# Will this change to a Trainium2 kernel pass its check?

The kernel runs 3 model parts in a row (ditl, mixerb, mamba370) on the 8 cores of one Trainium2 chip. It is written with Tile and Bass and kept as a source tree under src/, which a build step joins into one file. The check builds it, runs it in the instruction-level simulator with the race detector on, and compares the outputs with a reference. The source before the change passes.

## The change

~~~diff
--- a/src/ditl/norm2.py
+++ b/src/ditl/norm2.py
@@ -4,12 +4,16 @@
 def statistics(k, c, half, bs):
     g = lambda n: getattr(k.t, n + str(half))
     ownernorm.stats(k, c, g("nss")[:], g("nvar")[:], g("nrs")[:], k.t.blk4[:].rearrange("p q b -> p (q b)"), bs)
-def emit(k, c, half, bs, bt):
-    t, p = k.t, k.pe
+def scaled(k, c, half, bs):
+    t = k.t
     g = lambda n: getattr(t, n + str(half))
     k.dve.wait_ge(*c.rows_norm)
     ownernorm.scaled(k, c, g("x1")[:], g("nrs")[:], t.mrows[:, SCALE2, :], t.mrows[:, SHIFT2, :], g("h2c")[:], g("h2n")[:], bs)
-    p.wait_ge(k.DVE, c.dve)
+    c.h2n = c.dve
+def leave(k, c, half, bt):
+    t, p = k.t, k.pe
+    g = lambda n: getattr(t, n + str(half))
+    p.wait_ge(k.DVE, c.h2n)
     p.wait_ge(*c.bank[bt])
     for f in range(2):
         mm = p.transpose(bf16(k, bt)[:, f * 128:f * 128 + 128], g("h2n")[:, f * 128:f * 128 + 128], t.id[:])
--- a/src/mixerb/token_mix.py
+++ b/src/mixerb/token_mix.py
@@ -4,7 +4,7 @@
 from src.mixerb import config as cfg
 UP_AT = (1, 2, 3)
 PARTS = ((0, 512), (512, 256))
-def emit(k, c, b, x, x_arrival, x_first):
+def emit(k, c, b, x, x_arrival, x_first, between=None):
     t, p, p0, a0 = k.t, k.pe, c.pe, c.act
     wtu, wtd = getattr(t, f"wtu{b}"), getattr(t, f"wtd{b}")
     tile = lambda a, i: a[:].rearrange("p (q i) c -> p i q c", i=2)[:, i]
@@ -39,6 +39,10 @@
         residual()
     p.wait_ge(getattr(k.X, f"th{b}"), exchange.ARRIVED)
     up(0), up(1), up(2)
+    extra = int(between is not None)
+    if between:
+        c.pe = p0 + 3
+        between(k, c)
     if not x_first:
         residual()
     down(0), down(1), down(2)
@@ -47,8 +51,8 @@
         k.act.wait_ge(k.PE, p0 + UP_AT[j])
         col = cfg.PER_BLOCK * b + cfg.BTU + j
         k.act.activation(t.tg[:, j, :], wide(k, 2 * (j % 2), 768), ACT.Gelu_apprx_tanh, bias=t.vcolM[:, col:col + 1]).then_inc(k.ACT, 1)
-    c.pe, c.act = p0 + 7, a0 + 3
-    c.acc = p0 + 6
+    c.pe, c.act = p0 + 7 + extra, a0 + 3
+    c.acc = p0 + 6 + extra
     c.bank[0] = c.bank[1] = (k.ACT, a0 + 3)
     c.bank[2] = c.bank[3] = (k.ACT, a0 + 2)
 
--- a/src/schedule.py
+++ b/src/schedule.py
@@ -104,7 +104,8 @@
     mod.along_rows(k, c, mod.SCALE2, 6)
     c.rows_norm = (k.ACT, c.act)
     norm2.statistics(k, c, 1, 2)
-    norm2.emit(k, c, 1, 2, 5)
+    norm2.scaled(k, c, 1, 2)
+    norm2.leave(k, c, 1, 5)
     attention.prepare(k, c, 0)
     oproj.own_rows(k, c, 0, 5)
     oproj.prepare(k, c, 0, 5, c.pe, c.rows1)
@@ -133,18 +134,18 @@
             mfold.bias(k, c, 0, 5)
             mfold.gain(k, c, 0)
             oproj.owner(k, c, 0, 6)
-            norm2.statistics(k, c, 0, 2)
-            norm2.emit(k, c, 0, 2, 7)
-            finish.prepare(k, c, 0)
-            mfold.token_rows(k, c, 1, 5)
+            warm.spin(k, c, 6, 2)
         else:
             mlp.down(k, c, 0, 0, c.hid0, (2, 3))
             mfold.bias(k, c, 1, 5)
             mfold.gain(k, c, 1)
-        token_mix.emit(k, c, b, full, arrival, x_first=b == 1)
+        token_mix.emit(k, c, b, full, arrival, b == 1, None if b else half0_norm)
         if b == 1:
             exchange.await_credits(k, "rows")
-        warm.spin(k, c, 7, 2)
+        if b == 0:
+            norm2.leave(k, c, 0, 2)
+            mfold.token_rows(k, c, 1, 3)
+        warm.spin(k, c, 3 + 4 * b, 2)
         channel_norm.emit(k, c, b)
         warm.spin(k, c, 2, 2)
         channel_mlp.emit(k, c, b)
@@ -155,6 +156,7 @@
             mlp.down(k, c, 0, 1, c.hid0, (4, 5))
             bfold.vectors(k, c, 2)
             bfold.diagonals(k, c)
+            warm.spin(k, c, 4, 2)
         channel_mlp.owner(k, c, b, 3)
         if b == 0:
             k.pool.wait_ge(k.PE, c.pe)
@@ -164,6 +166,10 @@
         if b == 0:
             channel_mlp.send(k, c, b, full)
     return x
+def half0_norm(k, c):
+    norm2.statistics(k, c, 0, 0)
+    norm2.scaled(k, c, 0, 0)
+    finish.prepare(k, c, 0)
 def while_norm_travels(k, c):
     channel_mlp.send(k, c, 1, k.t.y1f)
 def filler(k, c):
~~~

## Review

The diff moves half 0's norm2 statistics and scaling into token_mix.emit through a new parameter named between, and it renumbers c.pe there. From the token_mix hunks: which PE counts do the function's residual, up, down and gelu steps wait on, and which banks do they write?

~~~text
$ cat -n src/mixerb/token_mix.py | sed -n '1,70p'
1	from src.common import exchange
2	from src.common.kit import ACT, wide
3	from src.common.stream import wait
4	from src.mixerb import config as cfg
5	UP_AT = (1, 2, 3)
6	PARTS = ((0, 512), (512, 256))
7	def emit(k, c, b, x, x_arrival, x_first):
8	    t, p, p0, a0 = k.t, k.pe, c.pe, c.act
9	    wtu, wtd = getattr(t, f"wtu{b}"), getattr(t, f"wtd{b}")
10	    tile = lambda a, i: a[:].rearrange("p (q i) c -> p i q c", i=2)[:, i]
11	    acc = lambda i, c0, n: wide(k, 4 + 2 * i, 768)[:, c0:c0 + n]
12	    def up(j):
13	        if j < 2:
14	            p.wait_ge(*c.bank[2 * j])
15	            p.wait_ge(*c.bank[2 * j + 1])
16	        else:
17	            p.wait_ge(k.ACT, a0 + 1)
18	        for i in range(2):
19	            for c0, n in PARTS:
20	                q = c0 // 256
21	                mm = p.matmul(wide(k, 2 * (j % 2), 768)[:, c0:c0 + n], lhsT=wtu[:, i, j * 128:j * 128 + 128], rhs=tile(t.hA, i)[:, q:q + n // 256, :], start=i == 0, stop=i == 1)
22	        mm.then_inc(k.PE, 1)
23	    def down(j):
24	        p.wait_ge(k.ACT, a0 + 1 + j)
25	        for i in range(2):
26	            for c0, n in PARTS:
27	                mm = p.matmul(acc(i, c0, n), lhsT=wtd[:, j, i * 128:i * 128 + 128], rhs=t.tg[:, j, c0:c0 + n], start=False, stop=j == 2)
28	            if j == 2 or i == 1:
29	                mm.then_inc(k.PE, 1)
30	    def residual():
31	        p.wait_ge(x_arrival, exchange.ARRIVED)
32	        for i in range(2):
33	            for c0, n in PARTS:
34	                q = c0 // 256
35	                p.wait_ge(*c.bank[4 + 2 * i + (c0 > 0)])
36	                p.matmul(acc(i, c0, n), lhsT=t.id[:], rhs=tile(x, i)[:, q:q + n // 256, :], start=True, stop=False)
37	    wait(k, p, cfg.l_tok(b))
38	    if x_first:
39	        residual()
40	    p.wait_ge(getattr(k.X, f"th{b}"), exchange.ARRIVED)
41	    up(0), up(1), up(2)
42	    if not x_first:
43	        residual()
44	    down(0), down(1), down(2)
45	    k.act.wait_ge(k.DVE, c.vcolM)
46	    for j in range(3):
47	        k.act.wait_ge(k.PE, p0 + UP_AT[j])
48	        col = cfg.PER_BLOCK * b + cfg.BTU + j
49	        k.act.activation(t.tg[:, j, :], wide(k, 2 * (j % 2), 768), ACT.Gelu_apprx_tanh, bias=t.vcolM[:, col:col + 1]).then_inc(k.ACT, 1)
50	    c.pe, c.act = p0 + 7, a0 + 3
51	    c.acc = p0 + 6
52	    c.bank[0] = c.bank[1] = (k.ACT, a0 + 3)
53	    c.bank[2] = c.bank[3] = (k.ACT, a0 + 2)
~~~

up(0), up(1), up(2) raise PE to p0+3; up(0) and up(2) write wide(k, 0, 768), and gelu 2 reads that after p0+3. Hazards: statistics with bs=0 overwriting bank 0, extra PE or ACT counts, and engine order. From the diff's ownernorm.stats: which bank, waits and increments does it use?

~~~text
$ cat -n src/common/ownernorm.py | sed -n '1,50p'
1	from src.common.kit import ACT, ALU, f32
2	def squares(k, c, x, sums, scratch):
3	    k.act.wait_ge(k.DVE, c.dve)
4	    k.act.activation(scratch, x, ACT.Square, accum_out=sums[:, 1:2]).then_inc(k.ACT, 1)
5	    k.pool.wait_ge(k.DVE, c.dve)
6	    k.pool.tensor_scalar(sums[:, 2:3], sums[:, 0:1], -1.0, None, ALU.mult).then_inc(k.POOL, 1)
7	    c.act, c.pool = c.act + 1, c.pool + 1
8	    c.squared = (c.act, c.pool)
9	def stats(k, c, sums, var, rs, fold, bank):
10	    n, p = sums.shape[0], k.pe
11	    ps = f32(k, bank, 3, n)
12	    p.wait_ge(*c.bank[bank])
13	    p.matmul(ps, lhsT=k.t.epsr[:, 0:n], rhs=k.t.epsr[:, 128:131], start=True, stop=False)
14	    p.wait_ge(k.ACT, c.squared[0])
15	    p.wait_ge(k.POOL, c.squared[1])
16	    p.matmul(ps, lhsT=fold, rhs=sums, start=False, stop=True).then_inc(k.PE, 1)
17	    k.dve.wait_ge(k.PE, c.pe + 1)
18	    k.dve.tensor_scalar(var, ps[:, 2:3], ps[:, 0:1], ps[:, 1:2], ALU.mult, ALU.add).then_inc(k.DVE, 1)
19	    k.dve.wait_ge(k.DVE, c.dve + 1)
20	    k.dve.tensor_scalar(var, var, 1e-6, None, ALU.max).then_inc(k.DVE, 1)
21	    k.pool.wait_ge(k.DVE, c.dve + 2)
22	    k.pool.tensor_tensor(rs, var, k.t.mhalf[:n, 0:1], ALU.pow).then_inc(k.POOL, 1)
23	    c.dve, c.pe, c.pool = c.dve + 2, c.pe + 1, c.pool + 1
24	    c.rs[bank] = c.pool
25	def scaled(k, c, x, rs, gain, shift, mid, out, bank):
26	    v, d0, n = k.dve, c.dve, x.shape[0]
27	    v.scalar_tensor_tensor(mid, x, f32(k, bank, 1, n), gain, ALU.subtract, ALU.mult).then_inc(k.DVE, 1)
28	    v.wait_ge(k.DVE, d0 + 1)
29	    v.wait_ge(k.POOL, c.rs[bank])
30	    v.scalar_tensor_tensor(out, mid, rs, shift, ALU.mult, ALU.add).then_inc(k.DVE, 1)
31	    c.dve = d0 + 2
32	    c.bank[bank] = (k.DVE, d0 + 1)
~~~

ownernorm.stats opens bank 0 with start=True on PE after up(2), behind c.bank[0]; its one PE increment matches extra, and lines 9 to 32 raise no ACT count. From wide and f32 in those lines: which definitions fix where in PSUM their columns start?

~~~text
$ grep -rnE 'def (wide|f32|bf16)\b|psum|bank\[[^]]*\] *=|\.banks?\b *=' src
src/ditl/norm1.py:47:        c.bank[n] = (k.ACT, c.act)
src/ditl/norm1.py:54:    c.bank[n] = (k.DVE, c.dve)
src/ditl/norm2.py:21:    c.bank[bt] = (k.ACT, c.act)
src/ditl/finish.py:19:    c.bank[bank] = (k.DVE, d0 + 1)
src/ditl/attention.py:63:    c.bank[0:4] = [(k.ACT, a0 + 1 + u) for u in range(4)]
src/ditl/attention.py:69:    c.bank[4], c.bank[7], c.bank[6] = (k.DVE, d0 + C_AT[2]), (k.DVE, d0 + C_AT[3]), (k.DVE, d0 + 14)
src/ditl/attention.py:80:        c.bank[u] = (k.ACT, a0 + 1 + u)
src/ditl/attention.py:117:    c.bank[6] = (k.DVE, c.dve)
src/ditl/qkv.py:13:    c.bank[Q] = (k.DVE, c.qT)
src/ditl/qkv.py:31:    c.bank[K] = (k.ACT, a0 + 1)
src/ditl/qkv.py:52:    c.bank[V] = (k.ACT, c.act)
src/ditl/qkv.py:64:    c.bank[Q] = (k.ACT, c.act)
src/ditl/modulation.py:21:    c.bank[5] = (k.DVE, d0 + 1)
src/ditl/modulation.py:30:    c.bank[bank] = (k.DVE, c.dve)
src/ditl/modulation.py:45:    c.bank[bank] = (k.DVE, c.dve)
src/ditl/modulation.py:82:    c.bank[bank] = (k.ACT, c.act)
src/ditl/oproj.py:24:    c.bank[bank] = (k.DVE, c.dve)
src/ditl/oproj.py:56:    c.bank[bank] = (k.DVE, d0 + 1)
src/mixerb/channel_mlp.py:52:            c.bank[0], c.bank[1] = (k.ACT, c.chT[0][0]), (k.DVE, c.chT[0][1])
src/mixerb/channel_mlp.py:53:            c.bank[2], c.bank[3] = (k.ACT, a0 + 4), (k.DVE, d0 + 1)
src/mixerb/channel_mlp.py:57:    c.bank[4], c.bank[5] = (k.ACT, a0 + 7), (k.ACT, a0 + 8)
src/mixerb/channel_mlp.py:65:    c.bank[bank] = (k.DVE, c.dve)
src/mixerb/fold.py:17:    c.bank[bank] = (k.DVE, d0 + 1)
src/mixerb/fold.py:30:    c.bank[bank] = (k.ACT, c.act)
src/mixerb/fold.py:45:    c.bank[bank] = (k.DVE, c.dve)
src/mixerb/channel_norm.py:40:    c.bank[4] = c.bank[5] = (k.ACT, a0 + 1)
src/mixerb/channel_norm.py:41:    c.bank[6] = c.bank[7] = (k.ACT, a0 + 2)
src/mixerb/token_mix.py:52:    c.bank[0] = c.bank[1] = (k.ACT, a0 + 3)
src/mixerb/token_mix.py:53:    c.bank[2] = c.bank[3] = (k.ACT, a0 + 2)
src/common/kit.py:18:def f32(k, b, n=512, p=128):
src/common/kit.py:20:def bf16(k, b, n=1024, p=128):
src/common/kit.py:22:def wide(k, b, n):
src/common/arena.py:24:    with nc.sbuf_tensor("arena", [128, LIMIT - ORIGIN - 64], mybir.dt.uint8) as _, nc.psum_tensor("banks", [128, 8, 512], F32) as banks:
src/common/ownernorm.py:32:    c.bank[bank] = (k.DVE, d0 + 1)
src/mamba370/mix.py:21:    c.bank[bank] = (k.DVE, c.dve)
src/mamba370/mix.py:41:    c.bank[bank] = (k.DVE, d0 + 1)
src/mamba370/link.py:15:    c.bank[bank] = (k.DVE, c.dve)
src/mamba370/link.py:39:    c.bank[bank] = (k.DVE, c.dve)
src/mamba370/decay.py:25:    c.bank[0] = (k.DVE, c.dve)
src/mamba370/decay.py:43:    c.bank[7] = (k.DVE, d0 + 1)
(46 lines in all)
~~~

kit.py:18 and 22 define f32 and wide, and arena.py:24 makes PSUM 8 banks of 512 F32 columns, but the column starts were not shown. From kit.py:18-22: does f32(k, 0, 3, n) fall inside the columns that wide(k, 0, 768) covers?

~~~text
$ cat -n src/common/kit.py | sed -n '1,40p'
1	from types import SimpleNamespace
2	from concourse import mybir
3	F32, BF16 = mybir.dt.float32, mybir.dt.bfloat16
4	ALU, ACT, AX = mybir.AluOpType, mybir.ActivationFunctionType, mybir.AxisListType
5	HALVES = (1, 0)
6	def open_kit(tc, ins, t, banks, arrivals, gates, credits):
7	    nc = tc.nc
8	    k = SimpleNamespace(tc=tc, nc=nc, ins=ins, t=t, banks=banks, pe=nc.tensor, act=nc.scalar, dve=nc.vector, pool=nc.gpsimd, sp=nc.sync)
9	    for n in ("PE", "ACT", "DVE", "POOL"):
10	        setattr(k, n, tc.alloc_semaphore("count_" + n.lower()))
11	    k.X = SimpleNamespace(**{n: tc.alloc_semaphore("x_" + n, fresh=True) for n in arrivals})
12	    k.L = SimpleNamespace(**{n: tc.alloc_semaphore("l_" + n) for n in gates})
13	    k.C = SimpleNamespace(**{n: tc.alloc_semaphore("c_" + n, fresh=True) for n in credits})
14	    k.D = SimpleNamespace(**{n: tc.alloc_semaphore("d_" + n) for n in credits})
15	    return k
16	def start_counts(k):
17	    return SimpleNamespace(pe=0, act=0, dve=0, pool=0, sent=0, bank=[(k.PE, 0)] * 8, rs=[0] * 8)
18	def f32(k, b, n=512, p=128):
19	    return k.banks[:p, b, :n]
20	def bf16(k, b, n=1024, p=128):
21	    return k.banks[:p, b, :].bitcast(BF16)[:, :n]
22	def wide(k, b, n):
23	    return k.banks[:, b:b + 2, :].rearrange("p b c -> p (b c)")[:, :n]
~~~

The diff's schedule.py hunks place norm2.leave inside the block loop. Which steps come before token_mix.emit there, and in which order?

~~~text
$ cat -n src/schedule.py | sed -n '92,171p'
92	    mod.send(k, c, t.mineB, t.mB, t.vcolB[:, dcfg.BMB:dcfg.BMB + 4], 0, c.mod_read, "modB")
93	def ditl_back(k, c):
94	    bfold.constants(k, c)
95	    oproj.own_rows(k, c, 1, 7)
96	    own = c.pe
97	    qkv.queries(k, c)
98	    mod.gathered(k, c)
99	    warm.spin(k, c, 2, 0)
100	    mod.along_rows(k, c, mod.GATE1, 1)
101	    c.rows1 = (k.ACT, c.act)
102	    oproj.prepare(k, c, 1, 7, own, c.rows1)
103	    oproj.owner(k, c, 1, 4)
104	    mod.along_rows(k, c, mod.SCALE2, 6)
105	    c.rows_norm = (k.ACT, c.act)
106	    norm2.statistics(k, c, 1, 2)
107	    norm2.emit(k, c, 1, 2, 5)
108	    attention.prepare(k, c, 0)
109	    oproj.own_rows(k, c, 0, 5)
110	    oproj.prepare(k, c, 0, 5, c.pe, c.rows1)
111	    mod.along_rows(k, c, mod.GATE2, 6)
112	    c.rows2 = (k.ACT, c.act)
113	    finish.prepare(k, c, 1)
114	    attention.transposes(k, c)
115	    warm.spin(k, c, 5, 5)
116	    mlp.up(k, c, 1, (2, 3))
117	    hid = c.hid
118	    attention.results(k, c, 0)
119	    mlp.down(k, c, 1, 0, hid, (0, 1))
120	    mlp.down(k, c, 1, 1, hid, (4, 5))
121	    mfold.columns(k, c, 6)
122	    mfold.token_rows(k, c, 0, 2)
123	    oproj.project(k, c, 0, 0, 7, (2, 3))
124	    oproj.project(k, c, 0, 1, 7, (2, 3))
125	    finish.emit(k, c, 1, 1)
126	def mixer(k, c):
127	    t = k.t
128	    x, sums, full, arrival = t.y01[:96, :], t.yss1[:96, :], t.y0f1, k.X.y01
129	    for b in mcfg.BLOCKS:
130	        token_norm.emit(k, c, b, x, sums, 3)
131	        if b == 0:
132	            finish.send(k, c, 1)
133	            mfold.bias(k, c, 0, 5)
134	            mfold.gain(k, c, 0)
135	            oproj.owner(k, c, 0, 6)
136	            norm2.statistics(k, c, 0, 2)
137	            norm2.emit(k, c, 0, 2, 7)
138	            finish.prepare(k, c, 0)
139	            mfold.token_rows(k, c, 1, 5)
140	        else:
141	            mlp.down(k, c, 0, 0, c.hid0, (2, 3))
142	            mfold.bias(k, c, 1, 5)
143	            mfold.gain(k, c, 1)
144	        token_mix.emit(k, c, b, full, arrival, x_first=b == 1)
145	        if b == 1:
146	            exchange.await_credits(k, "rows")
147	        warm.spin(k, c, 7, 2)
148	        channel_norm.emit(k, c, b)
149	        warm.spin(k, c, 2, 2)
150	        channel_mlp.emit(k, c, b)
151	        if b == 0:
152	            mlp.up(k, c, 0, (4, 5))
153	            c.hid0 = c.hid
154	        else:
155	            mlp.down(k, c, 0, 1, c.hid0, (4, 5))
156	            bfold.vectors(k, c, 2)
157	            bfold.diagonals(k, c)
158	        channel_mlp.owner(k, c, b, 3)
159	        if b == 0:
160	            k.pool.wait_ge(k.PE, c.pe)
161	            exchange.credit(k, "rows")
162	        x, sums = getattr(t, f"xn{b}")[:], getattr(t, f"xss{b}")[:]
163	        full, arrival = (t.xA, t.y1f)[b], getattr(k.X, f"xn{b}")
164	        if b == 0:
165	            channel_mlp.send(k, c, b, full)
166	    return x
167	def while_norm_travels(k, c):
168	    channel_mlp.send(k, c, 1, k.t.y1f)
169	def filler(k, c):
170	    finish.emit(k, c, 0, 5)
171	    finish.send(k, c, 0)
~~~

kit.py:18-23: f32(k, 0, 3, n) is columns 0 to 2 of bank 0, inside wide(k, 0, 768). schedule.py:130-144 lists the steps before token_mix, though not where c.bank[0] is set. Separately, from half0_norm: does finish.prepare wait or count on ACT ahead of the gelus?

~~~text
$ cat -n src/ditl/finish.py | sed -n '1,45p'
1	from src.common import exchange, ownersum
2	from src.common.kit import ALU, f32
3	from src.ditl.modulation import GATE2, GATE2_BIAS
4	def prepare(k, c, half):
5	    t, v = k.t, k.dve
6	    v.wait_ge(k.DVE, c.dve)
7	    v.wait_ge(*c.rows2)
8	    v.tensor_tensor(getattr(t, f"xb2{half}")[:], getattr(t, f"x1{half}")[:], t.mrows[:, GATE2_BIAS, :], ALU.add).then_inc(k.DVE, 1)
9	    c.dve = c.xb2 = c.dve + 1
10	def emit(k, c, half, bank):
11	    t, v, d0 = k.t, k.dve, c.dve
12	    g = lambda n: getattr(t, n + str(half))
13	    ownersum.emit(k, c, g("recv"), [getattr(k.X, f"rs{half}{s}") for s in "ab"], exchange.ARRIVED, 4, bank)
14	    v.wait_ge(k.PE, c.pe)
15	    v.tensor_tensor(g("x2")[:], f32(k, bank, 256), t.mrows[:, GATE2, :], ALU.mult).then_inc(k.DVE, 1)
16	    v.wait_ge(k.DVE, d0 + 1)
17	    v.scalar_tensor_tensor(g("y0")[:], g("x2")[:], 1.0, g("xb2")[:], ALU.mult, ALU.add, accum_out=g("yss")[:, 0:1]).then_inc(k.DVE, 1)
18	    c.dve = c.y0[half] = d0 + 2
19	    c.bank[bank] = (k.DVE, d0 + 1)
20	def send(k, c, half):
21	    k.pool.wait_ge(k.DVE, c.y0[half])
22	    exchange.spread_rows(k, c, getattr(k.t, f"y0f{half}")[:], getattr(k.t, f"y0{half}")[:], f"y0{half}")
~~~

finish.py:6-9 holds one DVE instruction and no ACT step, so finish.prepare adds nothing ahead of the gelus on ACT. Gelu 0 waits for c.vcolM on DVE, and stats waits on DVE behind up(2). Where are c.vcolM, c.squared and c.h2n set and used?

~~~text
$ grep -rnE 'c\.vcolM|c\.squared|squares\(|c\.h2n|c\.acc\b|def spin|ownernorm\.|\bc\.bank\[0\]|mfold\.|c\.rows_norm' src
src/ditl/norm2.py:6:    ownernorm.stats(k, c, g("nss")[:], g("nvar")[:], g("nrs")[:], k.t.blk4[:].rearrange("p q b -> p (q b)"), bs)
src/ditl/norm2.py:10:    k.dve.wait_ge(*c.rows_norm)
src/ditl/norm2.py:11:    ownernorm.scaled(k, c, g("x1")[:], g("nrs")[:], t.mrows[:, SCALE2, :], t.mrows[:, SHIFT2, :], g("h2c")[:], g("h2n")[:], bs)
src/ditl/oproj.py:57:    ownernorm.squares(k, c, g("x1")[:], g("nss"), g("nsq")[:])
src/mixerb/channel_mlp.py:52:            c.bank[0], c.bank[1] = (k.ACT, c.chT[0][0]), (k.DVE, c.chT[0][1])
src/mixerb/fold.py:16:    c.vcolM = d0 + 3
src/mixerb/fold.py:35:    p.wait_ge(k.DVE, c.vcolM)
src/mixerb/channel_norm.py:10:        v.wait_ge(k.PE, c.acc + i)
src/mixerb/token_norm.py:5:    ownernorm.squares(k, c, x, sums, t.tsq[:])
src/mixerb/token_norm.py:6:    ownernorm.stats(k, c, sums, g("tvar")[:], g("trs")[:], t.blk3[:96].rearrange("p q b -> p (q b)"), bank)
src/mixerb/token_norm.py:8:    ownernorm.scaled(k, c, x, g("trs")[:], t.tgb[:, 2 * b, :], t.tgb[:, 2 * b + 1, :], t.tmid[:], t.th[:], bank)
src/mixerb/token_mix.py:45:    k.act.wait_ge(k.DVE, c.vcolM)
src/mixerb/token_mix.py:51:    c.acc = p0 + 6
src/mixerb/token_mix.py:52:    c.bank[0] = c.bank[1] = (k.ACT, a0 + 3)
src/schedule.py:105:    c.rows_norm = (k.ACT, c.act)
src/schedule.py:121:    mfold.columns(k, c, 6)
src/schedule.py:122:    mfold.token_rows(k, c, 0, 2)
src/schedule.py:133:            mfold.bias(k, c, 0, 5)
src/schedule.py:134:            mfold.gain(k, c, 0)
src/schedule.py:139:            mfold.token_rows(k, c, 1, 5)
src/schedule.py:142:            mfold.bias(k, c, 1, 5)
src/schedule.py:143:            mfold.gain(k, c, 1)
src/common/warm.py:2:def spin(k, c, n, bank):
src/common/ownernorm.py:2:def squares(k, c, x, sums, scratch):
src/common/ownernorm.py:8:    c.squared = (c.act, c.pool)
src/common/ownernorm.py:14:    p.wait_ge(k.ACT, c.squared[0])
src/common/ownernorm.py:15:    p.wait_ge(k.POOL, c.squared[1])
src/mamba370/mix.py:25:def squares(k, c, bank):
src/mamba370/decay.py:17:    p.wait_ge(*c.bank[0])
src/mamba370/decay.py:25:    c.bank[0] = (k.DVE, c.dve)
src/mamba370/decay.py:63:    p.wait_ge(*c.bank[0])
src/mamba370/decay.py:75:    c.bank[0] = (k.DVE, c.dve)
src/mamba370/order.py:67:    mix.squares(k, c, 2)
~~~

c.vcolM is set at fold.py:16, reached through mfold.columns at schedule.py:121, ahead of the mixer; c.squared is set at ownernorm.py:8, called at oproj.py:57; the diff sets c.h2n in norm2.scaled and waits for it in norm2.leave. From oproj.py:57: which ACT count does stats wait on, and can it include a gelu?

~~~text
$ cat -n src/ditl/oproj.py | sed -n '34,60p'
34	    p.wait_ge(k.ACT, a0 + 1)
35	    for n, b in enumerate(banks):
36	        p.wait_ge(*c.bank[b])
37	        p.matmul(f32(k, b), lhsT=g("mixT")[:, i, :], rhs=t.wo[:, n * 512:n * 512 + 512], start=True, stop=True).then_inc(k.PE, 1)
38	    k.act.wait_ge(k.PE, p0 + 2)
39	    k.act.copy(g("opart")[:, i, 0:512], f32(k, banks[0])).then_inc(k.ACT, 1)
40	    k.dve.wait_ge(k.PE, p0 + 3)
41	    k.dve.tensor_copy(g("opart")[:, i, 512:1024], f32(k, banks[1])).then_inc(k.DVE, 1)
42	    c.pe, c.act, c.dve = p0 + 3, a0 + 2, c.dve + 1
43	    c.bank[bt], c.bank[banks[0]], c.bank[banks[1]] = (k.ACT, a0 + 1), (k.ACT, a0 + 2), (k.DVE, c.dve)
44	    k.pool.wait_ge(k.ACT, c.act)
45	    k.pool.wait_ge(k.DVE, c.dve)
46	    exchange.scatter_tile(k, c, g("orecv")[:, i, :], g("opart")[:, i, :], f"mix{half}{'ab'[i]}")
47	def owner(k, c, half, bank):
48	    t, v, d0 = k.t, k.dve, c.dve
49	    g = lambda n: getattr(t, n + str(half))
50	    ownersum.emit(k, c, g("orecv"), [getattr(k.X, f"mix{half}{s}") for s in "ab"], exchange.ARRIVED, 4, bank)
51	    v.wait_ge(k.PE, c.pe)
52	    v.tensor_tensor(g("x1")[:], f32(k, bank, 256), t.mrows[:, GATE1, :], ALU.mult).then_inc(k.DVE, 1)
53	    v.wait_ge(k.DVE, d0 + 1)
54	    v.scalar_tensor_tensor(g("x1")[:], g("x1")[:], 1.0, g("xb")[:], ALU.mult, ALU.add, accum_out=g("nss")[:, 0:1]).then_inc(k.DVE, 1)
55	    c.dve = d0 + 2
56	    c.bank[bank] = (k.DVE, d0 + 1)
57	    ownernorm.squares(k, c, g("x1")[:], g("nss"), g("nsq")[:])
~~~

From wide(k, 0, 768), columns 0 to 511 lie in bank 0, so the columns 0 to 2 that stats writes there are among those that up(2) writes. Does any assignment to c.bank let the wait for bank 0 cover the gelus?

~~~text
$ grep -rnE 'c\.bank\[.*\] *= |c\.bank *=|\.bank\b.* for |\bnss[01]\b|"nss"|\bblk4\b' src
src/ditl/norm1.py:47:        c.bank[n] = (k.ACT, c.act)
src/ditl/norm1.py:54:    c.bank[n] = (k.DVE, c.dve)
src/ditl/norm2.py:6:    ownernorm.stats(k, c, g("nss")[:], g("nvar")[:], g("nrs")[:], k.t.blk4[:].rearrange("p q b -> p (q b)"), bs)
src/ditl/norm2.py:21:    c.bank[bt] = (k.ACT, c.act)
src/ditl/mlp.py:21:    c.bank[banks[0]], c.bank[banks[1]] = (k.ACT, a0 + 3), (k.ACT, a0 + 4)
src/ditl/mlp.py:39:    c.bank[banks[0]], c.bank[banks[1]] = (k.ACT, c.act), (k.DVE, c.dve)
src/ditl/plan.py:20:        ("xb", [128, 256], F32), ("x1", [128, 256], F32), ("xb2", [128, 256], F32), ("nss", [128, 3], F32), ("nsq", [128, 256], BF16),
src/ditl/finish.py:19:    c.bank[bank] = (k.DVE, d0 + 1)
src/ditl/attention.py:63:    c.bank[0:4] = [(k.ACT, a0 + 1 + u) for u in range(4)]
src/ditl/attention.py:69:    c.bank[4], c.bank[7], c.bank[6] = (k.DVE, d0 + C_AT[2]), (k.DVE, d0 + C_AT[3]), (k.DVE, d0 + 14)
src/ditl/attention.py:80:        c.bank[u] = (k.ACT, a0 + 1 + u)
src/ditl/attention.py:101:        c.bank[T_BANK[i]] = (k.DVE, d0 + 2 * i + 1)
src/ditl/attention.py:117:    c.bank[6] = (k.DVE, c.dve)
src/ditl/qkv.py:13:    c.bank[Q] = (k.DVE, c.qT)
src/ditl/qkv.py:31:    c.bank[K] = (k.ACT, a0 + 1)
src/ditl/qkv.py:52:    c.bank[V] = (k.ACT, c.act)
src/ditl/qkv.py:64:    c.bank[Q] = (k.ACT, c.act)
src/ditl/modulation.py:21:    c.bank[5] = (k.DVE, d0 + 1)
src/ditl/modulation.py:30:    c.bank[bank] = (k.DVE, c.dve)
src/ditl/modulation.py:45:    c.bank[bank] = (k.DVE, c.dve)
src/ditl/modulation.py:82:    c.bank[bank] = (k.ACT, c.act)
src/ditl/oproj.py:24:    c.bank[bank] = (k.DVE, c.dve)
src/ditl/oproj.py:43:    c.bank[bt], c.bank[banks[0]], c.bank[banks[1]] = (k.ACT, a0 + 1), (k.ACT, a0 + 2), (k.DVE, c.dve)
src/ditl/oproj.py:54:    v.scalar_tensor_tensor(g("x1")[:], g("x1")[:], 1.0, g("xb")[:], ALU.mult, ALU.add, accum_out=g("nss")[:, 0:1]).then_inc(k.DVE, 1)
src/ditl/oproj.py:56:    c.bank[bank] = (k.DVE, d0 + 1)
src/ditl/oproj.py:57:    ownernorm.squares(k, c, g("x1")[:], g("nss"), g("nsq")[:])
src/mixerb/channel_mlp.py:40:        c.bank[FIRST[i]], c.bank[FIRST[i] + 1] = (k.ACT, a0 + ROWS_AT[i]), (k.DVE, d0 + 2 + i)
src/mixerb/channel_mlp.py:52:            c.bank[0], c.bank[1] = (k.ACT, c.chT[0][0]), (k.DVE, c.chT[0][1])
src/mixerb/channel_mlp.py:53:            c.bank[2], c.bank[3] = (k.ACT, a0 + 4), (k.DVE, d0 + 1)
src/mixerb/channel_mlp.py:57:    c.bank[4], c.bank[5] = (k.ACT, a0 + 7), (k.ACT, a0 + 8)
src/mixerb/channel_mlp.py:65:    c.bank[bank] = (k.DVE, c.dve)
src/mixerb/fold.py:17:    c.bank[bank] = (k.DVE, d0 + 1)
src/mixerb/fold.py:30:    c.bank[bank] = (k.ACT, c.act)
src/mixerb/fold.py:45:    c.bank[bank] = (k.DVE, c.dve)
src/mixerb/channel_norm.py:40:    c.bank[4] = c.bank[5] = (k.ACT, a0 + 1)
src/mixerb/channel_norm.py:41:    c.bank[6] = c.bank[7] = (k.ACT, a0 + 2)
src/mixerb/token_mix.py:52:    c.bank[0] = c.bank[1] = (k.ACT, a0 + 3)
src/mixerb/token_mix.py:53:    c.bank[2] = c.bank[3] = (k.ACT, a0 + 2)
src/common/setup.py:5:    ("blk3", [128, 3, 32], F32), ("blk4", [128, 4, 32], F32), ("blkr", [128, 3, 32], F32), ("mhalf", [128, 4], F32),
src/common/setup.py:34:    v.tensor_scalar(t.blk4[:], rows.to_broadcast([128, 4, 32]), 1.0 / 1024, None, ALU.mult).then_inc(k.DVE, 1)
(54 lines in all)
~~~

The diff puts norm2.leave after token_mix, and the count for bank 0 set by ownernorm.py:32 is replaced at token_mix.py:52. In norm2.py, which PE wait separates the DVE readers of bank 0 from later writers?

~~~text
$ cat -n src/ditl/norm2.py | sed -n '1,25p'
1	from src.common import exchange, ownernorm
2	from src.common.kit import bf16
3	from src.ditl.modulation import SCALE2, SHIFT2
4	def statistics(k, c, half, bs):
5	    g = lambda n: getattr(k.t, n + str(half))
6	    ownernorm.stats(k, c, g("nss")[:], g("nvar")[:], g("nrs")[:], k.t.blk4[:].rearrange("p q b -> p (q b)"), bs)
7	def emit(k, c, half, bs, bt):
8	    t, p = k.t, k.pe
9	    g = lambda n: getattr(t, n + str(half))
10	    k.dve.wait_ge(*c.rows_norm)
11	    ownernorm.scaled(k, c, g("x1")[:], g("nrs")[:], t.mrows[:, SCALE2, :], t.mrows[:, SHIFT2, :], g("h2c")[:], g("h2n")[:], bs)
12	    p.wait_ge(k.DVE, c.dve)
13	    p.wait_ge(*c.bank[bt])
14	    for f in range(2):
15	        mm = p.transpose(bf16(k, bt)[:, f * 128:f * 128 + 128], g("h2n")[:, f * 128:f * 128 + 128], t.id[:])
16	    mm.then_inc(k.PE, 1)
17	    c.pe += 1
18	    k.act.wait_ge(k.PE, c.pe)
19	    k.act.copy(g("h2T")[:].rearrange("p (q f) s -> p f q s", f=2), bf16(k, bt, 256).rearrange("p (f q s) -> p f q s", f=2, q=4)).then_inc(k.ACT, 1)
20	    c.act += 1
21	    c.bank[bt] = (k.ACT, c.act)
22	    k.pool.wait_ge(k.ACT, c.act)
23	    exchange.gather_slots(k, c, g("h2")[:], g("h2T")[:].rearrange("p j s -> p (j s)"), f"h2{half}")
~~~

The diff adds warm.spin calls with n set to 6 and to 4, and changes n in another from 7 to 3 for block 0, with 7 kept for block 1. From common/warm.py:2, does spin wait for its bank and does it raise the PE count?

~~~text
$ cat -n src/common/warm.py | sed -n '1,20p'
1	from src.common.kit import f32
2	def spin(k, c, n, bank):
3	    k.pe.wait_ge(*c.bank[bank])
4	    k.pe.wait_ge(k.DVE, c.ident)
5	    for _ in range(n):
6	        k.pe.matmul(f32(k, bank), lhsT=k.t.id[:], rhs=k.t.ones[:].unsqueeze(1).to_broadcast([128, 4, 128]), start=True, stop=True)
~~~

warm.py:2-6: the third argument of spin is a matmul count and the fourth is the bank, so the diff alters counts in bank 2, not banks, and spin waits for bank 2 without raising PE. oproj.py:57 runs before token_mix takes a0, so c.squared cannot cover a gelu. The diff replaces norm2.py:12 by a wait for c.h2n in leave, which holds the PE work after it behind the DVE reads of bank 0. Does the check report the unordered PE write in bank 0?

## Verdict

1. In block 0, half 0's statistics and scaling move from ahead of token_mix, with bank 2, to just after up(2), with bank 0.
2. Before, statistics finished ahead of up(0) in PE order, and up(0) to up(2) waited for bank owners or gelu 0 (token_mix.py:14-17).
3. Now up(2) writes wide(k, 0, 768), which includes all 512 columns of bank 0 (kit.py:22-23). The next PE work, stats, writes f32(k, 0, 3, n), columns 0 to 2 of bank 0 (kit.py:18-19, ownernorm.py:11-16).
4. Gelu 2 on ACT reads that area after PE p0+3 (token_mix.py:47-49), raised by up(2). Stats waits for c.bank[0], last set before the gelus, and for c.squared, set in oproj.owner (oproj.py:57). The entry (ACT, a0+3) is written only at token_mix.py:52, after between has returned. PE is held to a0+1 at most, while gelu 2 is a0+3. Nothing orders gelu 2's read with the stats write.
5. Counts close: stats adds one PE increment; UP_AT stays at 1 to 3, and extra shifts the end and c.acc. No ACT count is added (ownernorm.py:9-32, finish.py:6-9).
6. Gelu 0's c.vcolM is set before the mixer (schedule.py:121), so no wait cycle was found there.
7. The POOL order of the later gather was not followed and stays open, with less weight. Step 4 weighs most: a data race in bank 0.

Forecast: data race.

## The check

~~~text
tile_stack_ditl_mixerb_mamba370.py: 39 modules, 1782 lines
E   concourse.bass_interp.WorkerRaceCondition: Worker process crashed during simulation: 1 (exit code 1), 2 (exit code 1), 3 (exit code 1), 4 (exit code 1), 5 (exit code 1), 6 (exit code 1), 7 (exit code 1), 8 (exit code 1)
E   Worker 1 raised bass_rust.PsumBankConflict: PSUM bank conflict (core 0): Activation READ(banks) and the earlier PE WRITE(banks) both use PSUM bank 0, partitions 0-31, and nothing orders them: the earlier instruction is PE instruction #477 and engine Activation is only synchronized with PE instructions through #475. Two engines may not access one 2048-byte PSUM bank within the same 32-partition quadrant at the same time, reads included and whether or not their bytes overlap (here partitions 0-127 on PE and 0-127 on Activation): the bank is one single-ported RAM per partition and the hardware does not arbitrate. On trn2 the NEFF runs to completion and NRT reports TRAINIUM_NC_ERROR_TYPE_PSUM_COLLISION (NRT_EXEC_COMPLETED_WITH_ERR, code 1004), a colliding read can return corrupted data and a colliding Activation or DVE write is mostly dropped; measured for every pairing of a PE write, an Activation read or write and a DVE read or write in one block, clean across quadrants and across banks. Order the two with a semaphore wait, or put them on different banks. (neuron-cc's scheduler fen
E   Prior Instruction I-1358 :  PE Matmult wait:S[count_pool]>=19 out=[dt.float32@banks_set:[[4096, 128], [1, 3]]] in=[dt.float32@timed_kernel/nss0_203_set:[[3, 128], [1, 3]], dt.float32@timed_kernel/blk4_114_set:[[128, 128], [1, 128]]] start_tensor_calc=False stop_tensor_calc=True tile_size=(128, 128) tile_position=(0, 0)  update:S[count_pe]++1 layer=timed_kernel
E   Current Instruction I-1403 : ACT Activation wait:S[count_pe]>=71 out=[dt.bfloat16@timed_kernel/tg_165_set+1536:[[2304, 128], [1, 768]]] in=[dt.float32@banks_set:[[4096, 128], [1, 768]], dt.float32@timed_kernel/vcolM_250_set+2:[[40, 128], [1, 1]], 1, 0] func=ActivationFunctionType.Gelu_apprx_tanh  update:S[count_act]++1 layer=timed_kernel
E   Prior WRITE AP: PhysicalAccessPattern(ap=[[4096, 128], [1, 3]], offset=0, dtype=dt.float32, dynamic_ap_info=None, memref='banks', memsetref='banks_set', shape_register=None, bass_ap=None)
E   Current READ AP: PhysicalAccessPattern(ap=[[4096, 128], [1, 768]], offset=0, dtype=dt.float32, dynamic_ap_info=None, memref='banks', memsetref='banks_set', shape_register=None, bass_ap=None)
E   Prior Instruction Traceback:
E     File "test_sim_stack_ditl_mixerb_mamba370.py", line 1161, in test_tile_stack_ditl_mixerb_mamba370
E       _rtest()
E     File "test_sim_stack_ditl_mixerb_mamba370.py", line 867, in test_tile_stack_ditl_mixerb_mamba370
E       _ret = tile_stack_ditl_mixerb_mamba370_kernel(tc, ins, outs)
E     File "src/main.py:28, in tile_stack_ditl_mixerb_mamba370_kernel
E       done.update(schedule__emit(k))
E     File "src/schedule.py:34, in schedule__emit
E       x = schedule__mixer(k, c)
E     File "src/schedule.py:142, in schedule__mixer
E       mixerb_token_mix__emit(k, c, b, full, arrival, b == 1, None if b else schedule__half0_norm)
E     File "src/mixerb/token_mix.py:45, in mixerb_token_mix__emit
E       between(k, c)
E     File "src/schedule.py:170, in schedule__half0_norm
E       ditl_norm2__statistics(k, c, 0, 0)
E     File "src/ditl/norm2.py:6, in ditl_norm2__statistics
E       common_ownernorm__stats(k, c, g("nss")[:], g("nvar")[:], g("nrs")[:], k.t.blk4[:].rearrange("p q b -> p (q b)"), bs)
E     File "src/common/ownernorm.py:16, in common_ownernorm__stats
E       p.matmul(ps, lhsT=fold, rhs=sums, start=False, stop=True).then_inc(k.PE, 1)
E   Current Instruction Traceback:
E     File "test_sim_stack_ditl_mixerb_mamba370.py", line 1161, in test_tile_stack_ditl_mixerb_mamba370
E       _rtest()
E     File "test_sim_stack_ditl_mixerb_mamba370.py", line 867, in test_tile_stack_ditl_mixerb_mamba370
E       _ret = tile_stack_ditl_mixerb_mamba370_kernel(tc, ins, outs)
E     File "src/main.py:28, in tile_stack_ditl_mixerb_mamba370_kernel
E       done.update(schedule__emit(k))
E     File "src/schedule.py:34, in schedule__emit
E       x = schedule__mixer(k, c)
E     File "src/schedule.py:142, in schedule__mixer
E       mixerb_token_mix__emit(k, c, b, full, arrival, b == 1, None if b else schedule__half0_norm)
E     File "src/mixerb/token_mix.py:53, in mixerb_token_mix__emit
E       k.act.activation(t.tg[:, j, :], common_kit__wide(k, 2 * (j % 2), 768), common_kit__ACT.Gelu_apprx_tanh, bias=t.vcolM[:, col:col + 1]).then_inc(k.ACT, 1)
E   (The other workers' errors are in this exception's `raised`, and on stderr.)
1 failed
~~~

## Finding the cause

The run answered with a PSUM bank conflict in bank 0: stats (ownernorm.py:16) writes it and gelu 2 reads it. In the changed token_mix.py, residual for block 0 follows between, so banks 4 to 7 may be idle there. Which c.bank waits and writes does residual hold, and in what order?

~~~text
$ cat -n src/mixerb/token_mix.py | sed -n '30,57p'
30	    def residual():
31	        p.wait_ge(x_arrival, exchange.ARRIVED)
32	        for i in range(2):
33	            for c0, n in PARTS:
34	                q = c0 // 256
35	                p.wait_ge(*c.bank[4 + 2 * i + (c0 > 0)])
36	                p.matmul(acc(i, c0, n), lhsT=t.id[:], rhs=tile(x, i)[:, q:q + n // 256, :], start=True, stop=False)
37	    wait(k, p, cfg.l_tok(b))
38	    if x_first:
39	        residual()
40	    p.wait_ge(getattr(k.X, f"th{b}"), exchange.ARRIVED)
41	    up(0), up(1), up(2)
42	    extra = int(between is not None)
43	    if between:
44	        c.pe = p0 + 3
45	        between(k, c)
46	    if not x_first:
47	        residual()
48	    down(0), down(1), down(2)
49	    k.act.wait_ge(k.DVE, c.vcolM)
50	    for j in range(3):
51	        k.act.wait_ge(k.PE, p0 + UP_AT[j])
52	        col = cfg.PER_BLOCK * b + cfg.BTU + j
53	        k.act.activation(t.tg[:, j, :], wide(k, 2 * (j % 2), 768), ACT.Gelu_apprx_tanh, bias=t.vcolM[:, col:col + 1]).then_inc(k.ACT, 1)
54	    c.pe, c.act = p0 + 7 + extra, a0 + 3
55	    c.acc = p0 + 6 + extra
56	    c.bank[0] = c.bank[1] = (k.ACT, a0 + 3)
57	    c.bank[2] = c.bank[3] = (k.ACT, a0 + 2)
~~~

The diff moves token_rows for block 1 from ahead of token_mix with bank 5 to after norm2.leave with bank 3, a point the review left unread. In src/mixerb/fold.py, which waits, counts and readers go with token_rows?

~~~text
$ cat -n src/mixerb/fold.py | sed -n '1,50p'
1	from src.common.kit import ALU, bf16, f32
2	from src.common.stream import wait
3	from src.mixerb import config as cfg
4	def columns(k, c, bank):
5	    t, d0 = k.t, c.dve
6	    wait(k, k.pe, cfg.L_VEC)
7	    k.pe.wait_ge(*c.bank[bank])
8	    k.pe.transpose(bf16(k, bank, 40), t.vrowM[:], t.id[:40, :40]).then_inc(k.PE, 1)
9	    k.dve.wait_ge(k.PE, c.pe + 1)
10	    k.dve.tensor_copy(t.vcolM[:], bf16(k, bank, 40)).then_inc(k.DVE, 1)
11	    k.dve.wait_ge(k.DVE, d0 + 1)
12	    for b in cfg.BLOCKS:
13	        at = cfg.PER_BLOCK * b + cfg.BC
14	        k.dve.tensor_copy(getattr(t, f"bcb{b}")[:], t.vcolM[:, at:at + 6]).then_inc(k.DVE, 1)
15	    c.pe, c.dve = c.pe + 1, d0 + 3
16	    c.vcolM = d0 + 3
17	    c.bank[bank] = (k.DVE, d0 + 1)
18	def token_rows(k, c, b, bank):
19	    t, p = k.t, k.pe
20	    wait(k, p, cfg.L_VEC)
21	    p.wait_ge(*c.bank[bank])
22	    for n in range(2):
23	        for q in range(3):
24	            mm = p.matmul(k.banks[32 * q:32 * q + 32, bank, n * 256:n * 256 + 256], lhsT=t.ones[0:1, 0:32], rhs=t.trow[:, 2 * b + n, q * 256:q * 256 + 256], start=True, stop=True)
25	    mm.then_inc(k.PE, 1)
26	    c.pe += 1
27	    k.act.wait_ge(k.PE, c.pe)
28	    k.act.copy(t.tgb[:, 2 * b:2 * b + 2, :].rearrange("p n c -> p (n c)"), f32(k, bank, 512, 96)).then_inc(k.ACT, 1)
29	    c.act = c.tgb = c.act + 1
30	    c.bank[bank] = (k.ACT, c.act)
31	def bias(k, c, b, bank):
32	    t, p, v = k.t, k.pe, k.dve
33	    w, bcb, col = getattr(t, f"wcu{b}"), getattr(t, f"bcb{b}"), cfg.PER_BLOCK * b
34	    wait(k, p, cfg.l_up(b))
35	    p.wait_ge(k.DVE, c.vcolM)
36	    p.wait_ge(*c.bank[bank])
37	    for m in range(3):
38	        for kk in range(6):
39	            mm = p.matmul(f32(k, bank)[:, m:m + 1], lhsT=w[:, kk, m * 128:m * 128 + 128], rhs=bcb[:, kk:kk + 1], start=kk == 0, stop=kk == 5)
40	    mm.then_inc(k.PE, 1)
41	    c.pe = c.raw = c.pe + 1
42	    v.wait_ge(k.PE, c.pe)
43	    v.tensor_tensor(getattr(t, f"bupf{b}")[:], f32(k, bank, 3), t.vcolM[:, col + cfg.BUP:col + cfg.BUP + 3], ALU.add).then_inc(k.DVE, 1)
44	    c.dve += 1
45	    c.bank[bank] = (k.DVE, c.dve)
46	def gain(k, c, b):
47	    t, v = k.t, k.dve
48	    w, col = getattr(t, f"wcu{b}"), cfg.PER_BLOCK * b + cfg.GC
49	    v.wait_ge(k.PE, c.raw)
50	    for kk in range(6):
~~~

oproj.py:43 releases bt, which schedule.py:123-124 passes as 7, and attention.py:69 sets bank 7 earlier. Which places use banks 4 to 7?

~~~text
$ grep -rnE 'f32\(k|wide\(k|bf16\(k|T_BANK *=' src
src/ditl/norm1.py:39:        mm = k.pe.transpose(bf16(k, n)[:, kk * 128:kk * 128 + 128], t.xh[:, tt, kk * 128:kk * 128 + 128], t.id[:])
src/ditl/norm1.py:45:        k.act.copy(turned(k, n), bf16(k, n).rearrange("p (k t) -> p k t", k=8)).then_inc(k.ACT, 1)
src/ditl/norm1.py:52:    k.dve.tensor_copy(turned(k, n), bf16(k, n).rearrange("p (k t) -> p k t", k=8)).then_inc(k.DVE, 1)
src/ditl/norm2.py:19:        mm = p.transpose(bf16(k, bt)[:, f * 128:f * 128 + 128], g("h2n")[:, f * 128:f * 128 + 128], t.id[:])
src/ditl/norm2.py:23:    k.act.copy(g("h2T")[:].rearrange("p (q f) s -> p f q s", f=2), bf16(k, bt, 256).rearrange("p (f q s) -> p f q s", f=2, q=4)).then_inc(k.ACT, 1)
src/ditl/mlp.py:14:            mm = p.matmul(f32(k, b, 256), lhsT=t.wup[:, j, m * 128:m * 128 + 128], rhs=h2[:, :, j * 32:j * 32 + 32], start=j == 0, stop=j == 7)
src/ditl/mlp.py:17:        k.act.activation(hid[:, m].rearrange("p i (r a) -> p r i a", a=16), f32(k, b, 256).rearrange("p (r i a) -> p r i a", r=8, i=2),
src/ditl/mlp.py:31:            mm = p.matmul(f32(k, b), lhsT=g("hid")[:, m, i, :], rhs=t.wdn[:, m, n * 512:n * 512 + 512], start=m == 0, stop=m == 3)
src/ditl/mlp.py:35:    k.act.copy(g("part")[:, i, 0:512], f32(k, banks[0])).then_inc(k.ACT, 1)
src/ditl/mlp.py:37:    k.dve.tensor_copy(g("part")[:, i, 512:1024], f32(k, banks[1])).then_inc(k.DVE, 1)
src/ditl/finish.py:15:    v.tensor_tensor(g("x2")[:], f32(k, bank, 256), t.mrows[:, GATE2, :], ALU.mult).then_inc(k.DVE, 1)
src/ditl/attention.py:4:T_BANK = (4, 7)
src/ditl/attention.py:13:        p.matmul(f32(k, u), lhsT=t.qT[hs, q0:q0 + 128], rhs=t.kT[hs, :], start=True, stop=True).then_inc(k.PE, 1)
src/ditl/attention.py:22:        v.tensor_reduce(mx[:, u:u + 1], f32(k, u), AX.X, ALU.max, negate=True).then_inc(k.DVE, 1)
src/ditl/attention.py:25:        k.act.activation(pr[:, u, :], f32(k, u), ACT.Exp, bias=mx[:, u:u + 1], accum_out=sm[:, u:u + 1]).then_inc(k.ACT, 1)
src/ditl/attention.py:30:            mm = p.transpose(bf16(k, T_BANK[u % 2])[:, kt * 128:kt * 128 + 128], pr[:, u, kt * 128:kt * 128 + 128], t.id[:])
src/ditl/attention.py:36:        v.tensor_copy(pT[:, 0, u % 2].rearrange("p t c -> p (t c)"), bf16(k, T_BANK[u % 2], 512)).then_inc(k.DVE, 1)
src/ditl/attention.py:46:            mm = p.matmul(f32(k, 6)[:, u * 64:u * 64 + 64], lhsT=pT[:, 0, u % 2, kt, :], rhs=t.val[:, kt, hs], start=kt == 0, stop=kt == 3)
src/ditl/attention.py:54:        v.tensor_tensor(mix[:, i, :].rearrange("p (h e) -> p h e", h=2), f32(k, 6)[:, i * 128:i * 128 + 128].rearrange("p (h e) -> p h e", h=2),
src/ditl/attention.py:77:        v.tensor_reduce(mx[:, u:u + 1], f32(k, u), AX.X, ALU.max, negate=True).then_inc(k.DVE, 1)
src/ditl/attention.py:79:        k.act.activation(t.pr[:, u, :], f32(k, u), ACT.Exp, bias=mx[:, u:u + 1], accum_out=sm[:, u:u + 1]).then_inc(k.ACT, 1)
src/ditl/attention.py:90:                mm = p.transpose(bf16(k, T_BANK[b])[:, (u % 2) * 512 + kt * 128:(u % 2) * 512 + kt * 128 + 128], k.t.pr[:, u, kt * 128:kt * 128 + 128], k.t.id[:])
src/ditl/attention.py:99:        v.tensor_copy(t.pT[:, i].rearrange("p u t c -> p (u t c)"), bf16(k, T_BANK[i])).then_inc(k.DVE, 1)
src/ditl/attention.py:108:                mm = p.matmul(f32(k, 6)[:, i * 128 + u * 64:i * 128 + u * 64 + 64], lhsT=t.pT[:, i, u, kt, :], rhs=t.val[:, kt, hs], start=kt == 0, stop=kt == 3)
src/ditl/attention.py:113:        v.tensor_tensor(g("mix")[:, i, :].rearrange("p (h e) -> p h e", h=2), f32(k, 6)[:, i * 128:i * 128 + 128].rearrange("p (h e) -> p h e", h=2),
src/ditl/qkv.py:9:    k.dve.tensor_scalar(t.qT[:, half * 256:half * 256 + 256], f32(k, Q, 256), t.vcolB[:, cfg.BQ:cfg.BQ + 1], 0.125, ALU.add, ALU.mult).then_inc(k.DVE, 1)
src/ditl/qkv.py:22:        mk = p.matmul(f32(k, K), lhsT=t.wk[:, kk, :], rhs=t.hT[:, kk, :], start=kk == 0, stop=kk == 7)
src/ditl/qkv.py:23:        mq = p.matmul(f32(k, Q, 256), lhsT=t.wq[:, kk, :], rhs=t.hT[:, kk, 256:512], start=kk == 0, stop=kk == 7)
src/ditl/qkv.py:28:    k.act.activation(t.kT[:], f32(k, K), ACT.Identity, bias=t.vcolB[:, cfg.BK:cfg.BK + 1]).then_inc(k.ACT, 1)
src/ditl/qkv.py:40:        out = f32(k, V)[:, tt * 128:tt * 128 + 128]
src/ditl/qkv.py:50:    k.act.copy(t.val[:].rearrange("p t c -> p (t c)"), f32(k, V)).then_inc(k.ACT, 1)
src/ditl/qkv.py:57:        mm = p.matmul(f32(k, Q, 256), lhsT=t.wq[:, kk, :], rhs=t.hT[:, kk, 0:256], start=kk == 0, stop=kk == 7)
src/ditl/qkv.py:62:    k.act.activation(t.qT[:, 0:256], f32(k, Q, 256), ACT.Identity, bias=t.bq8[:], scale=0.125).then_inc(k.ACT, 1)
src/ditl/modulation.py:9:    k.pe.transpose(bf16(k, 5, 8), t.vrowA[:], t.id[:8, :8]).then_inc(k.PE, 1)
src/ditl/modulation.py:11:    k.dve.tensor_copy(t.vcolA[:, 0:8], bf16(k, 5, 8)).then_inc(k.DVE, 1)
src/ditl/modulation.py:26:    k.pe.transpose(bf16(k, bank, n), src, k.t.id[:n, :n]).then_inc(k.PE, 1)
src/ditl/modulation.py:28:    k.dve.tensor_copy(dst, bf16(k, bank, n)).then_inc(k.DVE, 1)
src/ditl/modulation.py:37:            mm = k.pe.matmul(f32(k, bank)[:, m:m + 1], lhsT=w[:, kk, m * 128:m * 128 + 128], rhs=k.t.sc[:, kk:kk + 1], start=kk == 0, stop=kk == 7)
src/ditl/modulation.py:43:    k.dve.tensor_tensor(mine[:], f32(k, bank, n), bias, ALU.add).then_inc(k.DVE, 1)
src/ditl/modulation.py:80:    k.act.copy(t.mrows[:, first:first + 2, :].rearrange("p n c -> p (n c)"), f32(k, bank)).then_inc(k.ACT, 1)
(107 lines in all)
~~~

token_mix.py:35-36 showed that residual waits for c.bank of banks 4, 5, 6 and 7 in turn, after between; fold.py:21-30 showed that token_rows waits for its bank and takes its own counts. The grep printed 40 of 107 lines, so it did not settle every user of banks 4 to 7. Does placing statistics in bank 7 remove the conflict?

The message names PE instruction #477, the second matmul of stats (ownernorm.py:16), writing bank 0, and the gelu at token_mix.py:53 reading it, with ACT synchronized with PE only through #475. up(2) fills wide(k, 0, 768), raises PE to p0+3, and the gelu of j=2 waits for that PE count. The line norm2.statistics(k, c, 0, 0) in half0_norm, called between up(2) and residual, then opens bank 0 behind a c.bank[0] set before the gelus, so the statistics overwrite three columns of up(2)'s result without waiting for the reader. Bank 7 has no such reader at this point: for block 0, residual opens it only after between, as the last bank, behind c.bank[7], which ownernorm.scaled sets to its DVE read.

~~~diff
--- a/src/schedule.py
+++ b/src/schedule.py
@@ -167,8 +167,8 @@
             channel_mlp.send(k, c, b, full)
     return x
 def half0_norm(k, c):
-    norm2.statistics(k, c, 0, 0)
-    norm2.scaled(k, c, 0, 0)
+    norm2.statistics(k, c, 0, 7)
+    norm2.scaled(k, c, 0, 7)
     finish.prepare(k, c, 0)
 def while_norm_travels(k, c):
     channel_mlp.send(k, c, 1, k.t.y1f)
~~~

The check likely passes: stats waits for bank 7's last reader, and residual waits in turn for the DVE read by ownernorm.scaled before it opens bank 7. The PE count keeps its one extra increment. A remaining fault, if any, would likely lie in the moved gather on POOL, which was not followed.

~~~text
tile_stack_ditl_mixerb_mamba370.py: 39 modules, 1782 lines
Relative error of output 0 in the simulator: 2.356e-03
Relative error of output 1 in the simulator: 5.168e-03
Relative error of output 2 in the simulator: 6.840e-03
1 passed
~~~

## Why

In the changed src/mixerb/token_mix.py, up(2) writes wide(k, 0, 768), which covers bank 0, and raises PE to p0+3, the count the third gelu waits for. half0_norm, called next, put norm2.statistics in bank 0. In src/common/ownernorm.py, PE waited for a c.bank[0] set before the gelus ahead of both stats matmuls, and for c.squared ahead of the second; token_mix.emit enters (ACT, a0+3) for bank 0 only after between returns. So nothing ordered the stats write and the gelu's read, and the check raised a PsumBankConflict naming this pair. The patch changed only the bank of statistics and scaled, from 0 to 7, and the run passed.

For half 0's norm2 statistics, bank 0 failed between up(2) and the third gelu's entry in c.bank; bank 2 held ahead of token_mix.emit, and bank 7 held between up(2) and residual.

Read before the verdict: src/mixerb/token_mix.py:1-70, src/common/ownernorm.py:1-50, src/common/kit.py:1-40, src/schedule.py:92-171, src/ditl/finish.py:1-45, src/ditl/oproj.py:34-60, src/ditl/norm2.py:1-25, src/common/warm.py:1-20.
